# Will this change to a Trainium2 kernel pass its check?

The kernel runs 4 model parts in a row (lintf, samvit, mingru, tinystar) on the 8 cores of one Trainium2 chip. It is written with Tile and Bass and kept as a source tree under src/, which a build step joins into one file. The check builds it, runs it in the instruction-level simulator with the race detector on, and compares the outputs with a reference. The source before the change passes.

## The change

~~~diff
--- a/src/common/exchange.py
+++ b/src/common/exchange.py
@@ -56,6 +56,31 @@
     p.foreign += [(ends[k][0], n, slots[k]) for k in range(2)] + [(sent, 16, mine)]
     return [Mark(end[0], n) for end in ends], Mark(sent, 16)
 def to_first(p, name, pieces, ready):
+    if name != "y0":
+        return to_first_(p, name, pieces, ready)
+    sems = [p.tc.alloc_semaphore(f"{name}_in{r}", fresh=True) for r in range(8)]
+    sent = p.tc.alloc_semaphore(f"{name}_out", fresh=True)
+    pool = p.nc.gpsimd
+    counts = [16] * 4 + [8] * 4
+    for arm in pool.switch_core_id(n=CORES_PER_NODE):
+        rank = arm.logical % 8
+        here, there = (logical_to_physical_core_id(k) for k in (arm.logical, arm.logical - rank))
+        first, mask = CoreAddress.from_physical(there), get_dma_mask_from_physical(here, there)
+        for m in flat(ready):
+            pool.wait_ge(m.sem, m.count)
+        for gathered, mine in pieces:
+            pool.remote_dma(gathered[rank], mine(rank), remote_sem=sems[rank], local_sem=sent, pid=first.pnc, routing_id=first.rid, dma_engine_mask=mask)
+        own = bin(mask).count("1")
+        if rank:
+            for r in range(8):
+                pool.nop().then_inc(sems[r], counts[r])
+        if own < 16:
+            pool.nop().then_inc(sent, 16 - own)
+    for gathered, mine in pieces:
+        p.foreign += [(sems[r], counts[r], gathered) for r in range(8)] + [(sent, 16, mine(0))]
+    for r in (1, 2, 3, 4, 5, 6, 7):
+        p.nc.sync.wait_ge(sems[r], counts[r])
+def to_first_(p, name, pieces, ready):
     arrived, sent = _semaphores(p, name)
     pool = p.nc.gpsimd
     for arm in pool.switch_core_id(n=CORES_PER_NODE):
--- a/src/samvit/scores.py
+++ b/src/samvit/scores.py
@@ -42,7 +42,8 @@
                 m = (lane if last else lane.quiet).matmul(out[par * 64 : par * 64 + 64, j, :], a, t("s.prT")[:, par, j, :], start=True, stop=True)
         marks.append(m)
     inverse, view = t("s.inverse"), lambda b: p.bank[b].ap[:, 0:384].rearrange("p (j r) -> p j r", j=3)
-    m = p.bank[SUMS].free = p.dve.after(marks[0]).reciprocal(inverse, view(SUMS))
+    m = p.bank[SUMS].free = p.act.after(marks[0]).activation(inverse, view(SUMS), FN.Ln)
+    m = p.act.after(m).activation(inverse, inverse, FN.Exp, scale=-1.0)
     p.bank[MIX].free = p.dve.after(marks[1], m).tensor_tensor(t("s.mT"), view(MIX), inverse, ALU.mult)
     return p.bank[MIX].free
 
~~~

## Review

The change gives the exchange named y0 one semaphore per sending rank and moves the reciprocal of the softmax sums to the Act engine. How does the existing file define the semaphores, the foreign list and the wait of to_first?

~~~text
$ cat -n src/common/exchange.py | sed -n '1,80p'
1	from concourse.libnrt import CoreAddress, get_dma_mask_from_physical, logical_to_physical_core_id
2	from concourse.replica_groups import get_cc_xor_peer_info
3	from src.common.isa import GROUP
4	from src.common.lanes import Mark
5	CORES_PER_NODE = 128
6	UPPER = 0xFF00
7	TO_FIRST = 4 * 16 + 4 * 8
8	class Sent:
9	    def __init__(self, here, there):
10	        self.here, self.there = here, there
11	def _semaphores(p, name):
12	    return [p.tc.alloc_semaphore(f"{name}_{end}", fresh=True) for end in ("in", "out")]
13	def _track(p, arrived, n, dst, sent, m, src):
14	    p.foreign += [(arrived, n, dst), (sent, m, src)]
15	    return Sent(Mark(sent, m), Mark(arrived, n))
16	def flat(marks):
17	    if isinstance(marks, (list, tuple)):
18	        return [m for part in marks for m in flat(part)]
19	    return [] if marks is None else [marks]
20	def _broadcast(p, name, dst, src, ready, **how):
21	    arrived, sent = _semaphores(p, name)
22	    pool, last = p.nc.gpsimd, flat(ready)
23	    p.pool.after(last[:-1])
24	    if not p.entered:
25	        how["bir_kernel_barrier"], p.entered = GROUP, True
26	    trigger = pool.remote_dma_broadcast_einops(dst, src, remote_sem=arrived, local_sem=sent, **how)
27	    if last:
28	        trigger.wait_op(last[-1].sem, last[-1].count, "sem-ge")
29	    return _track(p, arrived, trigger.ins.remote_sem_inc(), dst, sent, pool.remote_dma_broadcast_local_sem_inc, src)
30	def gather(p, name, every, mine, ready):
31	    return _broadcast(p, name, every, mine, ready, repeat="R p f -> S p R f")
32	def scatter(p, name, out, mine, ready, pattern="R p S f -> S p R f", **sizes):
33	    return _broadcast(p, name, out, mine, ready, rearrange=pattern, sizes=sizes or None)
34	def swap(p, *sends):
35	    ends = [_semaphores(p, name) for name, *_ in sends]
36	    pool = p.nc.gpsimd
37	    for arm in pool.switch_core_id(n=CORES_PER_NODE):
38	        peer = get_cc_xor_peer_info(arm.logical, 4)
39	        for (arrived, sent), (_, theirs, mine, ready) in zip(ends, sends):
40	            for m in flat(ready):
41	                pool.wait_ge(m.sem, m.count)
42	            pool.remote_dma(theirs, mine, remote_sem=arrived, local_sem=sent, pid=peer.peer_pid, routing_id=peer.peer_routing_id, dma_engine_mask=peer.peer_dma_mask & UPPER)
43	    n = bin(peer.peer_dma_mask & UPPER).count("1")
44	    return [_track(p, arrived, n, theirs, sent, n, mine) for (arrived, sent), (_, theirs, mine, _) in zip(ends, sends)]
45	def share(p, name, slots, mine, ready):
46	    ends = [_semaphores(p, f"{name}{k}") for k in range(2)]
47	    pool, sent = p.nc.gpsimd, ends[0][1]
48	    for arm in pool.switch_core_id(n=CORES_PER_NODE):
49	        peer, self_ = get_cc_xor_peer_info(arm.logical, 4), CoreAddress.from_physical(logical_to_physical_core_id(arm.logical))
50	        slot = 1 - arm.logical % 8 // 4
51	        for m in flat(ready):
52	            pool.wait_ge(m.sem, m.count)
53	        for pid, rid, mask in ((peer.peer_pid, peer.peer_routing_id, peer.peer_dma_mask), (self_.pnc, self_.rid, 0xFFFF & ~peer.peer_dma_mask)):
54	            pool.remote_dma(slots[slot], mine, remote_sem=ends[slot][0], local_sem=sent, pid=pid, routing_id=rid, dma_engine_mask=mask)
55	    n = bin(peer.peer_dma_mask).count("1")
56	    p.foreign += [(ends[k][0], n, slots[k]) for k in range(2)] + [(sent, 16, mine)]
57	    return [Mark(end[0], n) for end in ends], Mark(sent, 16)
58	def to_first(p, name, pieces, ready):
59	    arrived, sent = _semaphores(p, name)
60	    pool = p.nc.gpsimd
61	    for arm in pool.switch_core_id(n=CORES_PER_NODE):
62	        rank = arm.logical % 8
63	        here, there = (logical_to_physical_core_id(k) for k in (arm.logical, arm.logical - rank))
64	        first, mask = CoreAddress.from_physical(there), get_dma_mask_from_physical(here, there)
65	        for m in flat(ready):
66	            pool.wait_ge(m.sem, m.count)
67	        for gathered, mine in pieces:
68	            pool.remote_dma(gathered[rank], mine(rank), remote_sem=arrived, local_sem=sent, pid=first.pnc, routing_id=first.rid, dma_engine_mask=mask)
69	        own = len(pieces) * bin(mask).count("1")
70	        if rank:
71	            pool.nop().then_inc(arrived, len(pieces) * TO_FIRST)
72	        if own < len(pieces) * 16:
73	            pool.nop().then_inc(sent, len(pieces) * 16 - own)
74	    for gathered, mine in pieces:
75	        p.foreign += [(arrived, len(pieces) * TO_FIRST, gathered), (sent, len(pieces) * 16, mine(0))]
~~~

The old code uses one arrival semaphore with a total of len(pieces) times TO_FIRST, where TO_FIRST is 4*16 + 4*8 = 96, and to_first itself waits for no arrival. The new code has one per rank, and sync waits for ranks 1 to 7 but not for rank 0. Who calls to_first, and who uses the foreign list?

~~~text
$ grep -rnE 'to_first|foreign|"y0"|_out"|y[01]|gathered' src
src/schedule.py:43:        p.gathered = slots.gathered(p)
src/schedule.py:70:            other_work = lambda: exchange.to_first(p, "y0", [(slots.by_rank(p.gathered["y0"]), own)], l_mlp.output(p, 1, rest))
src/schedule.py:80:            y1 = m_windows.rows(p, tails.there)
src/schedule.py:89:            m_mlp.early(p, y1)
src/schedule.py:96:            outs = [(slots.by_fours(p.gathered[name]), lambda rank, name=name: t("m." + name)) for name in ("y1", "y2")]
src/schedule.py:97:            exchange.to_first(p, "y1y2", outs, [y1, y2])
src/schedule.py:101:            for name in ("y1", "y2"):
src/schedule.py:102:                p.foreign.append((h2s.here.sem, h2s.here.count, p.gathered[name]))
src/schedule.py:109:            outputs.copy(p, p.outs[0], p.gathered["y0"], 8)
src/schedule.py:110:            outputs.copy(p, p.outs[1], p.gathered["y1"], 4)
src/schedule.py:112:            outputs.copy(p, p.outs[2][m_config.LENGTH - n :, :], p.gathered["y2"][:n, :], 3)
src/schedule.py:113:            outputs.copy(p, p.outs[2][: m_config.LENGTH - n, :], p.gathered["y2"][n:, :], 7)
src/common/slots.py:17:OUTPUTS = {"y0": (1024, 512), "y1": (512, 768), "y2": (320, 512)}
src/common/slots.py:18:def gathered(p):
src/common/slots.py:19:    return {n: p.nc.dram_tensor("gathered_" + n, list(s), BF16)[:, :] for n, s in OUTPUTS.items()}
src/common/slots.py:20:def by_rank(gathered):
src/common/slots.py:21:    return gathered.rearrange("(r p) f -> r p f", r=8)
src/common/slots.py:22:def by_fours(gathered):
src/common/slots.py:23:    return gathered.rearrange("(m r j) f -> r m j f", r=8, j=4)
src/common/outputs.py:1:def copy(p, out, gathered, run):
src/common/outputs.py:3:    p.nc.sync.dma_start(out=long(out), in_=long(gathered))
src/common/exchange.py:14:    p.foreign += [(arrived, n, dst), (sent, m, src)]
src/common/exchange.py:56:    p.foreign += [(ends[k][0], n, slots[k]) for k in range(2)] + [(sent, 16, mine)]
src/common/exchange.py:58:def to_first(p, name, pieces, ready):
src/common/exchange.py:67:        for gathered, mine in pieces:
src/common/exchange.py:68:            pool.remote_dma(gathered[rank], mine(rank), remote_sem=arrived, local_sem=sent, pid=first.pnc, routing_id=first.rid, dma_engine_mask=mask)
src/common/exchange.py:74:    for gathered, mine in pieces:
src/common/exchange.py:75:        p.foreign += [(arrived, len(pieces) * TO_FIRST, gathered), (sent, len(pieces) * 16, mine(0))]
src/common/program.py:34:            self.foreign = []
src/common/program.py:37:            for sem, count, ap in self.foreign:
src/mingru/windows.py:30:    low.free = p.dve.after(a).tensor_copy(t("m.y1")[:, 0:512], low.ap[:N, :])
src/mingru/windows.py:31:    high.free = p.act.after(b).copy(t("m.y1")[:, 512:768], high.ap[:N, 0:256])
src/mingru/mlp.py:13:def early(p, y1):
src/mingru/mlp.py:15:    steps = [(k, *step) for k in range(4) for step in ((t("m.y1")[:, tile(k)], t("m.order")), bias_col(p, t("m.rows"), 0, tile(k), C.ROWS))]
src/mingru/mlp.py:16:    return onto_tiles(p, rows_of(p, 0), steps, [y1, bank.free])
src/mingru/plan.py:24:    *pack("act", 0, (A, T), [("m.y1", (64, 768), BF16)]),
~~~

The grep showed that to_first runs with one piece for y0 at src/schedule.py line 70, and that program.py sets the foreign list up at line 34 and walks it at line 37. In what order does schedule.py issue the exchanges, and what stands on sync?

~~~text
$ cat -n src/schedule.py | sed -n '1,80p'
1	from contextlib import ExitStack
2	from src.common import consts, exchange, norm, outputs, slots, warm
3	from src.common.isa import ALU, FN
4	from src.common.program import Program
5	from src.lintf import attend as l_attend
6	from src.lintf import loads as l_loads
7	from src.lintf import mix as l_mix
8	from src.lintf import mlp as l_mlp
9	from src.lintf import plan as l_plan
10	from src.mingru import config as m_config
11	from src.mingru import loads as m_loads
12	from src.mingru import mlp as m_mlp
13	from src.mingru import plan as m_plan
14	from src.mingru import scan as m_scan
15	from src.mingru import windows as m_windows
16	from src.samvit import attend as s_attend
17	from src.samvit import loads as s_loads
18	from src.samvit import mlp as s_mlp
19	from src.samvit import plan as s_plan
20	from src.samvit import scores as s_scores
21	from src.tinystar import attend as t_attend
22	from src.tinystar import keys as t_keys
23	from src.tinystar import loads as t_loads
24	from src.tinystar import mlp as t_mlp
25	from src.tinystar import plan as t_plan
26	from src.tinystar import query as t_query
27	from src.tinystar import total as t_total
28	PLAN = [*consts.PLAN, *slots.PLAN, *l_plan.PLAN, *s_plan.PLAN, *m_plan.PLAN, *t_plan.PLAN]
29	def fill(p, core):
30	    s_small, s_weights = s_loads.batches(p, core)
31	    m_small, gates, m_wo, m_mlp_weights = m_loads.batches(p)
32	    t_small, keys, values, t_first, t_late = t_loads.batches(p, core)
33	    for small in (s_small, m_small, t_small):
34	        p.stream.park(small)
35	    for batches in (s_weights, gates, keys, m_wo, m_mlp_weights, t_first, values, t_late):
36	        p.stream.add(batches)
37	def run(tc, ins, outs):
38	    with ExitStack() as stack, tc.manual_schedule():
39	        p = Program(tc, ins, outs, PLAN, stack)
40	        t, nc = p.t, p.nc
41	        p.stream.add(l_loads.batches(p))
42	        side = nc.vector.snap(nc.vector.partition_id() // 4)
43	        p.gathered = slots.gathered(p)
44	        with p.section("stack"):
45	            p.stream.through("l.rows2")
46	            core = nc.sync.partition_id()
47	            fill(p, core)
48	            norm.roots(p)
49	            consts.make(p)
50	            nc.gpsimd.remote_dma_hostgen_rebase()
51	            k, mine = l_attend.stage(p)
52	            states = exchange.gather(p, "states", t("l.states"), t("l.mine").rearrange("p j f -> p (j f)"), mine)
53	            s_attend.empty(p)
54	            p.stream.unpark("s.vec", "s.rows")
55	            p.stream.through("l.down1", after=states.here)
56	            parts = l_mlp.stage(p, l_mix.stage(p, k, states), lambda: s_attend.ahead(p), lambda: s_attend.prepare(p))
57	            norm.roots(p)
58	            rows, ready = l_mlp.send(p, 0, side, parts[0])
59	            p.stream.through("s.up1", after=rows.here)
60	            p.stream.through("s.down0", beside=True)
61	            late = lambda: rest.append(l_mlp.send(p, 1, side, parts[1])[1])
62	            rest = []
63	            qk, v = s_attend.stage(p, l_mlp.output(p, 0, ready), late)
64	            folds = m_windows.prepare(p)
65	            mT = s_scores.stage(p, qk, v)
66	            (heads,) = exchange.swap(p, ("heads", t("s.other"), t("s.mT").rearrange("p j r -> p (j r)"), mT))
67	            p.stream.through("m.gate", after=heads.here)
68	            s_mlp.early(p, mT)
69	            own = lambda rank: t("l.y")[:, 1 - rank // 4, :]
70	            other_work = lambda: exchange.to_first(p, "y0", [(slots.by_rank(p.gathered["y0"]), own)], l_mlp.output(p, 1, rest))
71	            halves, tails = s_mlp.stage(p, heads, other_work)
72	            p.stream.through("m.up", after=halves.here)
73	            ready = m_windows.ahead(p)
74	            doubled = t_keys.double(p)
75	            t_keys.turn(p, range(0, 5), (6, 7, 4, 5), doubled)
76	            piece = m_windows.stage(p, folds, ready, halves.there)
77	            p.act.engine.preload_act_table(FN.Silu)
78	            pieces = exchange.gather(p, "pieces", t("m.pieces"), t("m.piece").rearrange("p k r -> p (k r)"), piece)
79	            p.stream.through("t.wq0", after=pieces.here)
80	            y1 = m_windows.rows(p, tails.there)
~~~

What does program.py do with each entry of the foreign list, and how does it tie the entry to the readers of the tensor?

~~~text
$ cat -n src/common/program.py | sed -n '1,80p'
1	from contextlib import contextmanager
2	from src.common.arena import Arena
3	from src.common.lanes import EPOCH, Lane
4	from src.common.stream import Stream
5	class Bank:
6	    def __init__(self, ap):
7	        self.ap, self.free = ap, None
8	class Program:
9	    def __init__(self, tc, ins, outs, plan, stack):
10	        self.tc, self.nc = tc, tc.nc
11	        nc = tc.nc
12	        self.ins = {k: v[tuple(slice(None) for _ in v.shape)] for k, v in ins.items()}
13	        self.outs = [v[:, :] for v in outs]
14	        engines = dict(pe=nc.tensor, act=nc.scalar, dve=nc.vector, pool=nc.gpsimd)
15	        self.lanes = {k: Lane(k, e, tc.alloc_semaphore("lane_" + k)) for k, e in engines.items()}
16	        self.pe, self.act, self.dve, self.pool = (self.lanes[k] for k in engines)
17	        self.arena = Arena(tc, plan, stack)
18	        self.pairs = self.arena.pairs
19	        self.bank = [Bank(self.pairs[i // 2][:, i % 2, :]) for i in range(8)]
20	        self.stream = Stream(self)
21	        self.entered = False
22	    def t(self, name):
23	        return self.arena.ap(name)
24	    @contextmanager
25	    def section(self, name):
26	        done = {}
27	        EPOCH[0] += 1
28	        with self.tc.tile_critical(name=name, done=done):
29	            for lane in self.lanes.values():
30	                lane.begin()
31	            for bank in self.bank:
32	                bank.free = None
33	            self.stream.begin()
34	            self.foreign = []
35	            yield
36	            self.stream.finish(done)
37	            for sem, count, ap in self.foreign:
38	                done.setdefault((sem, count), []).append(whole(ap))
39	            for lane in self.lanes.values():
40	                assert lane.covered, f"{name}: the last instructions of {lane.name} raise nothing"
41	                if lane.count:
42	                    done.setdefault((lane.sem, lane.count), []).extend(whole(a) for a in lane.touched.values())
43	def whole(ap):
44	    t = ap.tensor
45	    return t[tuple(slice(None) for _ in t.shape)]
~~~

schedule.py line 70 sends y0 inside s_mlp.stage; program.py lines 37 and 38 record a whole tensor under each pair of semaphore and count. Hazards to settle: sync now blocks ahead of weight loads, rank 0 has no explicit wait, one tensor has eight completion semaphores, act lane order, and precision. How do the scores use the banks and s.inverse?

~~~text
$ cat -n src/samvit/scores.py | sed -n '1,60p'
1	from src.common.isa import ALU, FN, X
2	from src.common.turn import bf16
3	from src.common.warm import spin
4	from src.samvit.attend import EVEN, ODD
5	MIX, SUMS = 7, 3
6	def scores(p, par, qk):
7	    t, lo, bank = p.t, par * 64, p.bank[(EVEN, ODD)[par]]
8	    for j in range(3):
9	        lane = p.pe.after(qk)
10	        m = (lane if j == 2 else lane.quiet).matmul(bank.ap[:, j * 128 : j * 128 + 128], t("s.qT")[lo : lo + 64, j, :], t("s.kT")[lo : lo + 64, j, :], start=False, stop=True, skip_group_check=True)
11	    return m
12	def weights(p, par, m):
13	    t, bank = p.t, p.bank[(EVEN, ODD)[par]]
14	    s = bank.ap[:, 0:384].rearrange("p (j r) -> p j r", j=3)
15	    top, shifted = t("s.top")[:, par, :], t("s.shifted")[:, par, :, :]
16	    m = p.dve.after(m).tensor_reduce(top, s, X, ALU.max)
17	    m = bank.free = p.dve.after(m).tensor_tensor(shifted, s, top.rearrange("p (j a) -> p j a", a=1).to_broadcast([128, 3, 128]), ALU.subtract)
18	    return p.act.after(m).activation(t("s.pr")[:, par, :, :], shifted, FN.Exp)
19	def turned(p, par, m):
20	    t, bank = p.t, p.bank[par]
21	    dst = bf16(bank)[:, 0:384].rearrange("p (j r) -> p j r", j=3)
22	    for j in range(3):
23	        lane = p.pe.after(m, bank.free)
24	        k = (lane if j == 2 else lane.quiet).transpose(dst[:, j, :], t("s.pr")[:, par, j, :], t("ident"))
25	    bank.free = p.dve.after(k).tensor_copy(t("s.prT")[:, par, :, :], dst) if par == 0 else p.act.after(k).copy(t("s.prT")[:, par, :, :], dst)
26	    return bank.free
27	def stage(p, qk, v):
28	    t = p.t
29	    raw = [scores(p, par, qk) for par in range(2)]
30	    spin(p, 4, 3)
31	    raised = [weights(p, par, raw[par]) for par in range(2)]
32	    ready = [turned(p, par, raised[par]) for par in range(2)]
33	    spin(p, 4, 1)
34	    ones, marks = t("ones").to_broadcast([128, 64]), []
35	    for name in (SUMS, MIX):
36	        out = p.bank[name].ap[:, 0:384].rearrange("p (j r) -> p j r", j=3)
37	        for par in range(2):
38	            for j in range(3):
39	                lane = p.pe.after(ready[par], v, p.bank[name].free)
40	                a = ones if name == SUMS else t("s.v")[:, 2 * j + par, :]
41	                last = par == 1 and j == 2
42	                m = (lane if last else lane.quiet).matmul(out[par * 64 : par * 64 + 64, j, :], a, t("s.prT")[:, par, j, :], start=True, stop=True)
43	        marks.append(m)
44	    inverse, view = t("s.inverse"), lambda b: p.bank[b].ap[:, 0:384].rearrange("p (j r) -> p j r", j=3)
45	    m = p.bank[SUMS].free = p.dve.after(marks[0]).reciprocal(inverse, view(SUMS))
46	    p.bank[MIX].free = p.dve.after(marks[1], m).tensor_tensor(t("s.mT"), view(MIX), inverse, ALU.mult)
47	    return p.bank[MIX].free
~~~

Where do s.inverse and s.mT lie, with which type, and which tiles share their bytes?

~~~text
$ cat -n src/samvit/plan.py | sed -n '1,70p'
1	from src.common.arena import pack
2	from src.common.isa import BF16, F32
3	FIRST, A, M = "l_attend", "s_attend", "s_mlp"
4	PLAN = [
5	    *pack("const", 7360, (FIRST, M), [
6	        ("s.wide", (4, 768), BF16),
7	        ("s.tall", (18, 128), BF16),
8	        ("s.cols", (128, 66), F32),
9	        ("s.rows", (3, 768), BF16),
10	        ("s.half", (3, 768), BF16),
11	    ]),
12	    *pack("w2", 0, (FIRST, M), [
13	        ("s.wq", (128, 6, 384), BF16),
14	        ("s.wk", (128, 6, 384), BF16),
15	        ("s.wv", (128, 6, 384), BF16),
16	        ("s.own", (128, 3, 768), BF16),
17	        ("s.far", (128, 3, 768), BF16),
18	        ("s.up", (128, 6, 1536), BF16),
19	        ("s.down", (128, 12, 768), BF16),
20	    ]),
21	    *pack("w4", 18432, (FIRST, A), [("s.hank", (128, 6, 224), BF16)]),
22	    *pack("act", 0, (A, M), [
23	        ("s.xn", (128, 768), BF16),
24	        ("s.mT", (128, 3, 128), BF16),
25	    ]),
26	    *pack("act", 4096, (A, M), [
27	        ("s.hT", (128, 6, 128), BF16),
28	        ("s.qT", (128, 3, 128), BF16),
29	        ("s.kT", (128, 3, 128), BF16),
30	        ("s.v", (128, 6, 64), BF16),
31	        ("s.top", (128, 2, 3), F32),
32	        ("s.pr", (128, 2, 3, 128), BF16),
33	        ("s.prT", (128, 2, 3, 128), BF16),
34	    ]),
35	    *pack("act", 11392, (A, A), [
36	        ("s.shifted", (128, 2, 3, 128), F32),
37	        ("s.inverse", (128, 3, 128), F32),
38	    ]),
39	    *pack("act", 11392, (M, M), [
40	        ("s.xh", (128, 768), F32),
41	        ("s.h2T", (128, 6, 128), BF16),
42	        ("s.hid", (128, 12, 128), BF16),
43	        ("s.part", (128, 768), BF16),
44	    ]),
45	]
~~~

The lines showed that s.inverse is F32 at act bytes 14464 to 16000, and that the multiply on DVE waits for the Exp mark. How does the weight stream issue its loads, on which queue, and what would a wait on sync hold back?

~~~text
$ cat -n src/common/stream.py | sed -n '1,80p'
1	from src.common.isa import F32
2	from src.common.lanes import Mark
3	RING = 32
4	IN_FLIGHT = 3_000_000
5	class Batch:
6	    def __init__(self, name, loads, queue="sync"):
7	        self.name, self.loads, self.queue = name, loads, queue
8	def narrow(loads):
9	    cuts = {128: (0, 119, 128), 32: (0, 21, 28, 32)}
10	    out = []
11	    for dst, src in loads:
12	        at = cuts[dst.shape[0]]
13	        out += [(dst[a:b], src[a:b]) for a, b in zip(at, at[1:])]
14	    return out
15	class Stream:
16	    def __init__(self, program):
17	        self.nc = program.nc
18	        self.ring = [program.tc.alloc_semaphore(f"load{i}") for i in range(RING)]
19	        self.order, self.issued, self.parked = [], 0, {}
20	        self.begin()
21	    def begin(self):
22	        self.count, self.live, self.done, self.flying = [0] * RING, {}, [], []
23	    def add(self, batches):
24	        self.order += batches
25	    def through(self, name, after=None, beside=False):
26	        self.hold(after)
27	        while True:
28	            batch = self.order.pop(0)
29	            if beside:
30	                batch.loads = narrow(batch.loads)
31	            self.issue(batch)
32	            if batch.name == name:
33	                return
34	    def park(self, batches):
35	        self.parked |= {b.name: b for b in batches}
36	    def unpark(self, *names):
37	        for name in names:
38	            self.issue(self.parked.pop(name))
39	    def hold(self, mark):
40	        if mark is not None:
41	            self.nc.sync.wait_ge(mark.sem, mark.count)
42	    def issue(self, batch):
43	        self.live[batch.name] = self.load(batch.loads, getattr(self.nc, batch.queue))
44	    def load(self, loads, engine):
45	        slot = self.issued % RING
46	        self.issued += 1
47	        if self.count[slot]:
48	            engine.wait_ge(self.ring[slot], self.count[slot])
49	        self.count[slot] += 16 * len(loads)
50	        mark = Mark(self.ring[slot], self.count[slot])
51	        if engine is self.nc.sync:
52	            self.make_room(sum(size_of(dst) for dst, _ in loads), mark)
53	        for dst, src in loads:
54	            engine.dma_start(out=dst, in_=src).then_inc(self.ring[slot], 16)
55	        self.done += [(mark, dst) for dst, _ in loads]
56	        return mark
57	    def make_room(self, size, mark):
58	        while self.flying and sum(n for n, _ in self.flying) + size > IN_FLIGHT:
59	            _, oldest = self.flying.pop(0)
60	            self.nc.sync.wait_ge(oldest.sem, oldest.count)
61	        self.flying.append((size, mark))
62	    def mark(self, *names):
63	        return [self.live.get(n) for n in names]
64	    def finish(self, done):
65	        for mark, ap in self.done:
66	            t = ap.tensor
67	            done.setdefault((mark.sem, mark.count), []).append(t[tuple(slice(None) for _ in t.shape)])
68	def size_of(ap):
69	    n = 4 if ap.dtype == F32 else 2
70	    for k in ap.shape:
71	        n *= k
72	    return n
~~~

Where in the stages of s_mlp does the callback with the y0 exchange run, and what do these stages wait for?

~~~text
$ cat -n src/samvit/mlp.py | sed -n '1,80p'
1	from src.common import exchange
2	from src.common.gelu import up_gelu
3	from src.common.isa import ALU, FN
4	from src.common.mm import bias_row, chain
5	from src.common.norm import centred_halves, roots, statistics
6	from src.common.turn import bf16, scaled, turn
7	from src.common.vectors import SIX
8	from src.common.warm import spin
9	from src.samvit import config as C
10	RESIDUAL, PARTIAL = 1, 2
11	def halves(p, pair):
12	    return [p.pairs[pair][:, 0, :], p.pairs[pair][:, 1, 0:256]]
13	def early(p, mT):
14	    t, x = p.t, p.t("l.y")[:, 0, :]
15	    for c, out in enumerate(halves(p, RESIDUAL)):
16	        cols = C.COLS[c]
17	        steps = [(t("ident"), x[:, C.CHUNKS[c]]), bias_row(p, t("s.rows"), C.ROW_O, cols, 128)]
18	        steps += [(t("s.mT")[:, k, :], t("s.own")[:, k, cols], mT) for k in range(3)]
19	        chain(p, out, steps, [p.bank[2].free, p.bank[3].free, p.stream.mark("s.own")], part="first")
20	def projected(p, heads):
21	    t = p.t
22	    other = t("s.other").rearrange("p (k r) -> p k r", k=3)
23	    return [chain(p, out, [(other[:, k, :], t("s.far")[:, k, C.COLS[c]]) for k in range(3)], [heads.there, p.stream.mark("s.far")], part="next") for c, out in enumerate(halves(p, RESIDUAL))]
24	def norm(p, x1):
25	    t, cols = p.t, p.t("s.cols")
26	    row = p.pairs[RESIDUAL][:, :, :].rearrange("p a f -> p (a f)")[:, 0:768]
27	    root, shift, negated = (t("root")[:, i : i + 1] for i in range(3))
28	    m = statistics(p, row, C.COLS, t("stat"), t("mean"), root, C.EPS, x1, negated)
29	    xn = centred_halves(p, t("s.xn"), p.pairs[RESIDUAL][:, :, :], t("mean"), root, negated, shift, m)
30	    spin(p, 4, 2, after=p.steps[0])
31	    spin(p, 4, 2, after=p.steps[1])
32	    turned = turn(p, t("s.xn"), (6, 0), (SIX[4:6], SIX[0:4]), xn)
33	    marks = []
34	    for lane, bank, m0, tiles in ((p.dve, 0, turned[1], range(0, 4)), (p.act, 6, turned[0], range(4, 6))):
35	        for n, k in enumerate(tiles):
36	            m = scaled(p, lane, t("s.h2T")[:, k, :], bf16(p.bank[bank])[:, n * 128 : n * 128 + 128],
37	                       C.column(cols, C.TILES_M, k, C.GAIN_M), C.column(cols, C.TILES_M, k, C.BIAS_M), m0)
38	        p.bank[bank].free = m
39	        marks.append(m)
40	    spin(p, 4, 4, after=turned[1])
41	    xh = p.act.after(xn).activation(t("s.xh"), row, FN.Copy, scale=0.5)
42	    p.act.engine.preload_act_table(FN.Gelu_apprx_tanh)
43	    p.bank[2 * RESIDUAL].free = p.bank[2 * RESIDUAL + 1].free = xh
44	    return marks, xh
45	def stage(p, heads, gap):
46	    t = p.t
47	    p.stream.unpark("m.vec", "t.vec")
48	    x1 = projected(p, heads)
49	    spin(p, 4, 3)
50	    h2, xh = norm(p, x1)
51	    gap()
52	    hid = up_gelu(p, t("s.hid"), t("s.h2T"), t("s.up"), t("s.cols"), C.BIAS_UP, (0, 1, 6, 7), h2, [p.stream.mark(f"s.up{c}") for c in range(3)])
53	    roots(p)
54	    sent = []
55	    for c, out in enumerate(halves(p, PARTIAL)):
56	        steps = [bias_row(p, t("s.half"), C.ROW_DOWN, C.COLS[c], 128)]
57	        steps += [(t("s.hid")[:, j, :], t("s.down")[:, j, C.COLS[c]], hid[j], p.stream.mark(f"s.down{j // 4}")) for j in range(12)]
58	        m = chain(p, out, steps, p.bank[4 + c].free)
59	        m = p.bank[4 + c].free = p.dve.after(m, xh).tensor_tensor(t("s.part")[:, C.COLS[c]], out, t("s.xh")[:, C.COLS[c]], ALU.add)
60	        sent.append(exchange.scatter(p, f"halves{c}", t(f"s.halves{c}"), t("s.part")[:, C.COLS[c]], m, "R (m S j) c -> S (R m j) c", m=4, j=4))
61	    return sent
~~~

The lines showed that sync now stops behind seven waits between the m.gate and m.up loads. What follows line 80 of the schedule, and in which critical section do the output copies stand?

~~~text
$ cat -n src/schedule.py | sed -n '80,125p'
80	            y1 = m_windows.rows(p, tails.there)
81	            t_query.ahead(p)
82	            p.dve.after(p.stream.mark("t.vec")).tensor_scalar(t("t.eighth"), t("t.rows")[0:2, :], 0.125, None, ALU.mult)
83	            t_keys.turn(p, range(5, 8), (4, 5, 6, 7), doubled)
84	            warm.spin(p, 1, 4)
85	            g = m_scan.stage(p, pieces, ready)
86	            norm.roots(p)
87	            trail = exchange.scatter(p, "trail", t("m.gT"), t("m.g"), g)
88	            p.stream.through("t.wv", after=trail.here, beside=True)
89	            m_mlp.early(p, y1)
90	            t_keys.turn(p, range(8, 12), (3, 4, 5, 6), doubled)
91	            warm.spin(p, 1, 3)
92	            y2 = m_mlp.stage(p, trail)
93	            t_query.prepare(p, pieces.here)
94	            q, k, v = t_query.stage(p, y2)
95	            y2 = m_mlp.output(p)
96	            outs = [(slots.by_fours(p.gathered[name]), lambda rank, name=name: t("m." + name)) for name in ("y1", "y2")]
97	            exchange.to_first(p, "y1y2", outs, [y1, y2])
98	            mT = t_attend.stage(p, q, k, v)
99	            h2 = t_mlp.project(p, mT)
100	            h2s = exchange.gather(p, "h2s", t("t.h2s"), t("t.h2T").rearrange("p k r -> p (k r)"), h2)
101	            for name in ("y1", "y2"):
102	                p.foreign.append((h2s.here.sem, h2s.here.count, p.gathered[name]))
103	            t_mlp.rows(p)
104	            warm.spin(p, 6, 2)
105	            part = t_mlp.stage(p, h2s)
106	            shares = exchange.scatter(p, "shares", t("t.shares"), t("t.part"), part, "R p (S c) -> S p R c")
107	            exchange.gather(p, "all", t("t.all"), t("t.y"), t_total.stage(p, shares))
108	        with tc.If(core == 0):
109	            outputs.copy(p, p.outs[0], p.gathered["y0"], 8)
110	            outputs.copy(p, p.outs[1], p.gathered["y1"], 4)
111	            n = 8 * m_config.CRIT
112	            outputs.copy(p, p.outs[2][m_config.LENGTH - n :, :], p.gathered["y2"][:n, :], 3)
113	            outputs.copy(p, p.outs[2][: m_config.LENGTH - n, :], p.gathered["y2"][n:, :], 7)
114	        nc.scalar.dma_start(out=p.outs[3], in_=t("t.all").rearrange("p s c -> p (s c)"))
~~~

After the section, line 109 copies gathered y0 on sync. Which page in docs describes tile_critical, its done argument, and the limits on semaphores of one tensor?

~~~text
$ grep -rnE 'tile_critical|fresh|done' docs
(library or docs, not printed)
~~~

The grep pointed to docs/trainium-docs/programming-models/02-tile.md, lines 118 to 160, and line 147 says that a tile which more than one key of done= names counts as finished only once each of those keys has been reached. What do these rules say of the eight keys for gathered y0 and of later waits on sync?

~~~text
$ cat -n docs/trainium-docs/programming-models/02-tile.md | sed -n '114,175p'
(library or docs, not printed)
~~~

The page said that, for a section with done= that lists whole tiles, and DRAM tensors as t[:], Tile makes code after the section wait for the listed value of a tile if that code depends on what the body did with it, and that a tile named by more than one key needs every one of them. The Tile wait at the copy therefore includes rank 0. Which marks does l_mlp.output wait for in src/lintf/mlp.py, so that the y0 sends of other cores cannot depend on loads held back behind the sync wait of rank 0?

~~~text
$ cat -n src/lintf/mlp.py | sed -n '10,75p'
10	from src.lintf import config as C
11	from src.lintf.mix import ALL, RESIDUAL
12	PARTS = (4, 3)
13	def norm(p, x1, gap):
14	    t, cols, bank = p.t, p.t("l.cols"), p.bank[RESIDUAL]
15	    root = statistics(p, bank.ap, [ALL], t("stat"), t("mean"), t("root")[:, 0:1], C.EPS, x1)
16	    p.act.engine.preload_act_table(FN.Gelu_apprx_tanh)
17	    gap()
18	    spin(p, 2, 2, after=p.steps[0])
19	    spin(p, 2, 2, after=p.steps[1])
20	    xn = centred(p, t("l.xn"), bank.ap, t("mean"), t("root")[:, 0:1], root)
21	    bank.free = xn
22	    low, high = turn(p, t("l.xn"), (4, 5), (FOUR[0:2], FOUR[2:4]), xn)
23	    marks = []
24	    for lane, b, turned, first in ((p.dve, 4, low, 0), (p.act, 5, high, 2)):
25	        for n in range(2):
26	            k = first + n
27	            m = scaled(p, lane, t("l.h2T")[:, k, :], bf16(p.bank[b])[:, n * 128 : n * 128 + 128],
28	                       C.column(cols, C.NORM_M, k, C.GAIN), C.column(cols, C.NORM_M, k, C.BIAS), turned)
29	        p.bank[b].free = m
30	        marks.append(m)
31	    return marks
32	def product(p, slot, there):
33	    t, part = p.t, p.bank[PARTS[slot]]
34	    landed = [p.stream.mark(f"l.up{c}") for c in range(2)]
35	    xT = t("l.h2s")[:, slot, :].rearrange("p (k r) -> p k r", k=4)
36	    hid = up_gelu(p, t("l.hid")[:, slot, :, :], xT, t("l.up"), t("l.cols"), C.BIAS_UP, (0, 1), there, landed)
37	    steps = [(t("l.hid")[:, slot, j, :], t("l.down")[:, j, :], hid[j], p.stream.mark(f"l.down{j // 4}")) for j in range(8)]
38	    return chain(p, part.ap, steps, part.free)
39	def stage(p, x1, gap, behind):
40	    t, bank = p.t, p.bank[RESIDUAL]
41	    spin(p, 2, 2)
42	    h2 = norm(p, x1, gap)
43	    there, here = exchange.share(p, "h2", [t("l.h2s")[:, k, :] for k in range(2)], t("l.h2T").rearrange("p k r -> p (k r)"), h2)
44	    p.stream.through("s.wv", after=here, beside=True)
45	    m = chain(p, bank.ap, [bias_row(p, t("l.rows"), C.ROW_DOWN, ALL, 128)], bank.free, part="next")
46	    bank.free = p.residual = p.act.after(m).copy(t("l.x1z")[:, 0, :], bank.ap)
47	    behind()
48	    spin(p, 2, 5)
49	    spin(p, 2, 2, after=p.residual)
50	    return [product(p, slot, there[slot]) for slot in range(2)]
51	def send(p, slot, side, part):
52	    t, bank = p.t, p.bank[PARTS[slot]]
53	    own = 1 - side if slot == 0 else side
54	    residual = t("l.x1z")[:, bass.ds(own, 1), :].rearrange("p a n -> p (a n)")
55	    bank.free = p.dve.after(part, p.residual, p.empty).tensor_tensor(t("l.q")[:, slot, :], bank.ap, residual, ALU.add)
56	    (sent,) = exchange.swap(p, (f"q{slot}", t("l.qfar")[:, slot, :], t("l.q")[:, slot, :], bank.free))
57	    return sent, [sent.there, bank.free]
58	def output(p, slot, ready):
59	    t, s = p.t, slice(slot, slot + 1)
60	    return p.dve.after(ready).tensor_tensor(t("l.y")[:, s, :], t("l.q")[:, s, :], t("l.qfar")[:, s, :], ALU.add)
~~~

l_mlp.output waits for the q1 swap, traced before the new sync waits. The mask of each single rank and the stock of ids stay open. Does the changed kernel pass its check?

## Verdict

1. The change gives y0 one arrival semaphore per rank (16 for ranks 0-3, 8 for 4-7), adds sync waits for ranks 1-7, and moves the reciprocal to Act as Ln then Exp.
2. Before, one semaphore counted TO_FIRST = 4*16 + 4*8 = 96 for the copy at src/schedule.py line 109.
3. Rank 0 has no explicit wait. The foreign list holds all eight pairs, program.py lines 37-38 list gathered under each, and Tile counts a tile as finished once each key that names it has been reached. The copy therefore waits for rank 0 too.
4. Deadlock: the waits hold back m.up and later loads. Each y0 send waits for l_mlp.output, which needs the q1 swap, traced earlier. Other ranks satisfy their sync waits with Pool nops. No cycle was found.
5. Scores: Ln waits for marks[0], Exp for Ln, and the DVE multiply for Exp and marks[1]. Bank 3 is freed by the Ln that reads it, and s_mlp.early waits for that. s.inverse is F32, so precision likely holds. Its bytes 14464-16000 meet s.h2T, which is written after the matmuls of s_mlp.early, which wait for the multiply.
6. Open: the mask bits per rank. The total of 96 fits the split. A wrong split would hang or pass early. Also open: seven more fresh ids.
7. The heaviest risk is the split, likely right since TO_FIRST is written as 4*16 + 4*8.

Forecast: passes.

## The check

~~~text
tile_stack_lintf_samvit_mingru_tinystar.py: 46 modules, 1739 lines
Relative error of output 0 in the simulator: 3.418e-03
Relative error of output 1 in the simulator: 4.462e-03
Relative error of output 2 in the simulator: 5.462e-03
Relative error of output 3 in the simulator: 6.476e-03
1 passed
~~~

## What the pass rests on

The check passed with relative errors from 3.418e-03 to 6.476e-03, so the rank counts and the fresh ids hold in this run. The pass does not show what protects the piece of rank 0, which has no explicit sync wait. Does the done entry of sems[0] alone order that piece before the copy of y0?

The foreign entry for sems[0] guards the rows of gathered y0 that rank 0 sends to itself. The explicit sync waits cover ranks 1 to 7, and the entry (sent, 16, mine(0)) lists l.y, not gathered. Tile takes its wait for sems[0] from the entry that this patch removes. Without it the copy at src/schedule.py line 109 has no wait for the arrival of the piece of rank 0, so the race detector should report RaceCondition on gathered_y0 between the remote DMA of rank 0 and the copy on sync.

~~~diff
--- a/src/common/exchange.py
+++ b/src/common/exchange.py
@@ -77,7 +77,7 @@
         if own < 16:
             pool.nop().then_inc(sent, 16 - own)
     for gathered, mine in pieces:
-        p.foreign += [(sems[r], counts[r], gathered) for r in range(8)] + [(sent, 16, mine(0))]
+        p.foreign += [(sems[r], counts[r], gathered) for r in range(1, 8)] + [(sent, 16, mine(0))]
     for r in (1, 2, 3, 4, 5, 6, 7):
         p.nc.sync.wait_ge(sems[r], counts[r])
 def to_first_(p, name, pieces, ready):
~~~

The kernel likely builds and the run on core 0 should end with a data race: RaceCondition on gathered_y0 between the remote DMA that rank 0 sends to itself and the copy on sync at src/common/outputs.py line 3.

~~~text
tile_stack_lintf_samvit_mingru_tinystar.py: 46 modules, 1739 lines
E   concourse.bass_interp.WorkerRaceCondition: Worker process crashed during simulation: 1 (exit code 1)
E   Worker 1 raised bass_rust.RaceCondition: Multi-core race on gathered_y0: prior op issued by core 0, current op issued by core 0 (detected on core 0)
E   READ(gathered_y0) without proper synchronization with prior op WRITE(gathered_y0) that updates y0_in0 to 16, but this READ only waited on y0_in0 >= 0. The current op is SDMA packets on HWDGE queue of SP (qSPDynamicHW) engines 0,1,2,3,4,5,6,7,8,9,10,11,12,13,14,15 (#119 on engine 0).
E   Prior Instruction I-2828 :  PL RemoteDMAHostgenTriggerAnt wait:S[lane_dve]>=51 out=[dt.bfloat16@gathered_y0_set:[[1, 1], [1, 65536]]] in=[dt.bfloat16@timed_kernel/l.y_1692_set+512:[[1024, 128], [1, 512]]] local_sem_update=SyncUpdate(sync_type='semaphore', id=157, ant_name='y0_out', update_mode='sem-add-imm', update_value=16, update_reg=None) dma_engine_masks=[65535] alu_ops=[0] n_srcs=[1] n_dsts=[1] dst_core_ids=[4] dst_routing_ids=[0] dst_write_sems=[149] dst_write_sem_names=['y0_in0'] src_core_ids=[256] src_read_sems=[256] src_read_sem_names=['']  layer=timed_kernel
E   Current Instruction I-6970 :  SP DMACopy wait:S[y0_in1]>=16 out=[dt.bfloat16@out_0_set:[[32768, 16], [1, 32768]]] in=[dt.bfloat16@gathered_y0_set:[[32768, 16], [1, 32768]]] queue=qSPDynamicHW mode=Copy oob_is_err=True cce_op=AluOpType.bypass single_packet=False ant_dge_precooked=False  update:S[DMAHW1_88]+=16 layer=timed_kernel
E   Prior WRITE AP: PhysicalAccessPattern(ap=[[1, 1], [1, 65536]], offset=0, dtype=dt.bfloat16, dynamic_ap_info=None, memref='gathered_y0', memsetref='gathered_y0_set', shape_register=None, bass_ap=None)
E   Current READ AP: PhysicalAccessPattern(ap=[[32768, 16], [1, 32768]], offset=0, dtype=dt.bfloat16, dynamic_ap_info=None, memref='gathered_y0', memsetref='gathered_y0_set', shape_register=None, bass_ap=None)
E   Shadow view of prior WRITE:688
E   Shadow view of current READ:1163
E   Prior Instruction Traceback:
E     File "test_sim_stack_lintf_samvit_mingru_tinystar.py", line 1161, in test_tile_stack_lintf_samvit_mingru_tinystar
E       _rtest()
E     File "test_sim_stack_lintf_samvit_mingru_tinystar.py", line 867, in test_tile_stack_lintf_samvit_mingru_tinystar
E       _ret = tile_stack_lintf_samvit_mingru_tinystar_kernel(tc, ins, outs)
E     File "src/main.py:18, in tile_stack_lintf_samvit_mingru_tinystar_kernel
E       schedule__run(tc, ins, outs)
E     File "src/schedule.py:71, in schedule__run
E       halves, tails = samvit_mlp__stage(p, heads, other_work)
E     File "src/samvit/mlp.py:51, in samvit_mlp__stage
E       gap()
E     File "src/schedule.py:70, in <lambda>
E       other_work = lambda: common_exchange__to_first(p, "y0", [(common_slots__by_rank(p.gathered["y0"]), own)], lintf_mlp__output(p, 1, rest))
E     File "src/common/exchange.py:72, in common_exchange__to_first
E       pool.remote_dma(gathered[rank], mine(rank), remote_sem=sems[rank], local_sem=sent, pid=first.pnc, routing_id=first.rid, dma_engine_mask=mask)
E   Current Instruction Traceback:
E     File "test_sim_stack_lintf_samvit_mingru_tinystar.py", line 1161, in test_tile_stack_lintf_samvit_mingru_tinystar
E       _rtest()
E     File "test_sim_stack_lintf_samvit_mingru_tinystar.py", line 867, in test_tile_stack_lintf_samvit_mingru_tinystar
E       _ret = tile_stack_lintf_samvit_mingru_tinystar_kernel(tc, ins, outs)
E     File "src/main.py:18, in tile_stack_lintf_samvit_mingru_tinystar_kernel
E       schedule__run(tc, ins, outs)
E     File "src/schedule.py:109, in schedule__run
E       common_outputs__copy(p, p.outs[0], p.gathered["y0"], 8)
E     File "src/common/outputs.py:3, in common_outputs__copy
E       p.nc.sync.dma_start(out=long(out), in_=long(gathered))
E   caused by RuntimeError: in instruction I-6970: OpDebugInfo(OpDebugInfoData { op_name: None, tensorizer_id: None, filename: Some("tile_stack_lintf_samvit_mingru_tinystar.py"), lineno: Some(382), bass_funcname: Some("common_outputs__copy"), kernel_name: Some("test_tile_stack_lintf_samvit_mingru_tinystar:timed_kernel"), 
1 failed
~~~

## Why

The sync waits in src/common/exchange.py name y0_in1 to y0_in7, not y0_in0. The piece that rank 0 sends to itself is covered by the foreign entry for sems[0], which src/common/program.py lines 37 and 38 put into done as the whole tensor. By 02-tile.md, with done= and DRAM tensors listed as t[:], Tile makes a dependent access after the section wait for the listed value, and for all values if several keys name the tensor. Without that entry the run stopped with RaceCondition on gathered_y0: the copy at src/common/outputs.py line 3 had no wait for y0_in0 to reach 16. The runs do not isolate the seven explicit waits or the Ln and Exp steps.

In these runs the copy of gathered_y0 held where the counts listed for it in done covered every piece's arrival, and raced where the arrival of rank 0's piece was neither listed nor waited for.

Read before the verdict: src/common/exchange.py:1-80, src/schedule.py:1-80, src/common/program.py:1-80, src/samvit/scores.py:1-60, src/samvit/plan.py:1-70, src/common/stream.py:1-80, src/samvit/mlp.py:1-80, src/schedule.py:80-125, docs/trainium-docs/programming-models/02-tile.md:114-175, src/lintf/mlp.py:10-75.
